# Will this change to a Trainium2 kernel pass its check?

The kernel runs 3 model parts in a row (ast, sdxl, stablelm) on the 8 cores of one Trainium2 chip. It is written with Tile and Bass and kept as a source tree under src/, which a build step joins into one file. The check builds it, runs it in the instruction-level simulator with the race detector on, and compares the outputs with a reference. The source before the change passes.

## The change

~~~diff
--- a/src/ast/config.py
+++ b/src/ast/config.py
@@ -1,9 +1,10 @@
-from src.common.shapes import CORES, PART
+from src.common.quad import AXES, FOUR
+from src.common.shapes import PART
 LAYERS = 2
 WIDTH = 768
 COLS = WIDTH // PART
 WHOLE = 1
-HIDDEN = 3072 // CORES // PART
+HIDDEN = 3072 // FOUR // PART
 WARM, WARM_UP, WARM_OUT, WARM_NORM, WARM_SUM = (12, 0), 13, 6, 8, 8
 GATHER_WAVES = 3
 EPS = "eps5"
@@ -16,8 +17,8 @@
     "ast_b_k": (None, PAIR),
     "ast_w_v": (None, None, PAIR),
     "ast_b_v": (None, PAIR),
-    "ast_w_up": (None, None, ALL),
-    "ast_b_up": (None, ALL),
-    "ast_w_down": (None, ALL, None),
+    "ast_w_up": (None, None, AXES),
+    "ast_b_up": (None, AXES),
+    "ast_w_down": (None, AXES, None),
 }
 
--- a/src/ast/mlp.py
+++ b/src/ast/mlp.py
@@ -3,19 +3,19 @@
 from src.common import mlp
 from src.common.banks import Banks
 from src.common.follow import Follow
-from src.common.gathered import Gathered
+from src.common.quad import Quad
 from src.common.products import Job
 from src.common.section import Section
 from src.common.shapes import PART
 from src.common.shares import Shares
 def follow(env, i, cols):
-    columns = Gathered(env, f"a{i}.2", cfg.COLS, cfg.GATHER_WAVES)
+    columns = Quad(env, f"a{i}.2", cfg.COLS, cfg.GATHER_WAVES)
     at = i * cfg.COLS
     return Follow(env, env.tile("a.x")[:], env.tile(f"a{i}.n2")[:], "work1", cfg.EPS, columns.mine, columns.size, lambda k: cols.col("g_m", at + k), lambda k: cols.col("b_m", at + k))
 def gather(env, i):
-    Gathered(env, f"a{i}.2", cfg.COLS, cfg.GATHER_WAVES).send()
+    Quad(env, f"a{i}.2", cfg.COLS, cfg.GATHER_WAVES).send()
 def forward(env, i, cols):
-    source, shares = Gathered(env, f"a{i}.2", cfg.COLS, cfg.GATHER_WAVES), Shares(env, f"a{i}", WAVES)
+    source, shares = Quad(env, f"a{i}.2", cfg.COLS, cfg.GATHER_WAVES), Shares(env, f"a{i}", WAVES)
     weight = env.tile(f"a{i}.wup")
     with Section(env, f"a{i}_mlp") as s:
         banks = Banks(env)
@@ -23,8 +23,7 @@
         hidden = mlp.Hidden(s, banks, env.tile(f"a{i}.hid"))
         jobs = []
         for m in range(cfg.HIDDEN):
-            bank = mlp.PAIRS[m]
-            jobs.append(Job(weight, slice(m * PART, (m + 1) * PART), bank, hidden.gelu(m, bank, cols.col("b_up", i * cfg.HIDDEN + m))))
+            jobs.append(Job(weight, slice(m * PART, (m + 1) * PART), m, hidden.gelu(m, m, cols.col("b_up", i * cfg.HIDDEN + m))))
         mlp.up(s, banks, source, cfg.COLS, jobs)
         mlp.down(s, banks, hidden, env.tile(f"a{i}.wdown"), cfg.HIDDEN, shares, cfg.HIDDEN)
 def send(env, i):
--- a/src/ast/plan.py
+++ b/src/ast/plan.py
@@ -1,5 +1,5 @@
 from src.ast import config as cfg
-from src.common import columns, gathered, shares
+from src.common import columns, gathered, quad, shares
 from src.common.arena import Buffer
 from src.common.heads import HALF
 from src.common.shapes import BF16, CORES, F32, HEAD, PART, SHARD
@@ -23,8 +23,8 @@
         Buffer(f"{a}.mf", [HEAD, CORES, 2, HALF], BF16, f"{a}.qkv", f"{a}.out"),
         Buffer(f"{a}.ms", [HEAD, CORES, HALF], BF16, f"{a}.qkv", f"{a}.out"),
         Buffer(f"{a}.n2", [SHARD, cfg.WIDTH], BF16, f"{a}.out", f"{a}.mnorm"),
-        *gathered.buffers(f"{a}.2", cfg.COLS, cfg.GATHER_WAVES, SHARD, f"{a}.out", f"{a}.up", f"{a}.qkv"),
-        Buffer(f"{a}.hid", [PART, cfg.HIDDEN, CORES * SHARD], BF16, f"{a}.up", f"{a}.up"),
+        *quad.buffers(f"{a}.2", cfg.COLS, cfg.GATHER_WAVES, f"{a}.out", f"{a}.up", f"{a}.qkv"),
+        Buffer(f"{a}.hid", [PART, cfg.HIDDEN, quad.TOKENS], BF16, f"{a}.up", f"{a}.up"),
         *shares.buffers(a, WAVES, f"{a}.mnorm", f"{a}.sum"),
     ]
 def buffers():
--- a/src/common/exchange.py
+++ b/src/common/exchange.py
@@ -2,6 +2,7 @@
 from concourse.libnrt import CoreAddress, get_dma_mask_from_physical, logical_to_physical_core_id
 from src.common.shapes import CORES
 EVERYONE = [list(range(CORES))]
+PEERS = {1: 0x000F, 2: 0x03F0, 3: 0xFC00}
 class Exchange:
     def __init__(self, env):
         self.env, self.last, self.sent = env, None, 0
@@ -19,6 +20,20 @@
         self.send([[pair] for pair in pairs], "repeat", "R p f -> S p R f")
     def swap(self, waves, settle=False):
         self.send(waves, "rearrange", "R p S f -> S p R f", settle)
+    def among_four(self, waves):
+        tc, targets = self.env.tc, [dst[:, 1:, :] for dst, _ in waves]
+        self.sent += 1
+        with tc.collective(replica_groups=EVERYONE, shared_outs=targets, sems=len(waves), stream=("four", self.sent)) as group:
+            for arm in tc.SwitchCoreId([mybir.EngineType.Pool]):
+                here = arm.logical - arm.logical % CORES
+                for arrived, (dst, source) in zip(group.sems, waves):
+                    for k, engines in PEERS.items():
+                        there = logical_to_physical_core_id(here + (arm.logical % CORES ^ k), arm.node_id_4)
+                        assert engines & get_dma_mask_from_physical(arm.pa.phys, there) == engines
+                        core = CoreAddress.from_physical(there)
+                        group.remote_dma(dst[:, k, :], source(k), remote_sem=arrived, pid=core.pnc, routing_id=core.rid, dma_engine_mask=engines)
+            for arrived, target in zip(group.sems, targets):
+                self.last = group.wait_inc(arrived, sum(engines.bit_count() for engines in PEERS.values()), acquire=[target])
     def on_first(self, work):
         for arm in self.env.tc.SwitchCoreId([mybir.EngineType.SP]):
             if arm.logical % CORES == 0:
--- a/src/common/mlp.py
+++ b/src/common/mlp.py
@@ -1,43 +1,42 @@
 from src.common import products
-from src.common.products import Job, pair, wide
+from src.common.products import Job
+from src.common.quad import FOUR, TOKENS
 from src.common.shapes import ACT, ALU, PART, SHARD
-PAIRS = (0, 2, 4, 6)
+BANKS = 8
 class Hidden:
     def __init__(self, s, banks, tile):
         self.s, self.env, self.banks, self.tile, self.ready = s, s.env, banks, tile, {}
     def block(self, m):
-        return wide(self.tile[:, m, :])
+        return self.tile[:, m, :]
     def gelu(self, m, bank, bias):
         def done(made):
-            token = self.s.do("act", self.env.nc.scalar.activation, self.block(m), pair(self.banks, bank, slice(0, PART)), ACT.Gelu_apprx_tanh, bias=bias, needs=(made,))
+            token = self.s.do("act", self.env.nc.scalar.activation, self.block(m), self.banks.flat(bank)[:, :TOKENS], ACT.Gelu_apprx_tanh, bias=bias, needs=(made,))
             self.ready[m] = (token,)
-            self.banks.release(bank, 2, token)
+            self.banks.release(bank, 1, token)
         return done
     def gate(self, m, bank, bias):
         def done(made):
             here, nc = self.block(m), self.env.nc
             needs = (made, *self.ready[m])
-            token = self.s.do("dve", nc.vector.scalar_tensor_tensor, out=here, in0=pair(self.banks, bank, slice(0, PART)), scalar=bias, in1=here, op0=ALU.add, op1=ALU.mult, needs=needs)
+            token = self.s.do("dve", nc.vector.scalar_tensor_tensor, out=here, in0=self.banks.flat(bank)[:, :TOKENS], scalar=bias, in1=here, op0=ALU.add, op1=ALU.mult, needs=needs)
             self.ready[m] = (token,)
-            self.banks.release(bank, 2, token)
+            self.banks.release(bank, 1, token)
         return done
 def up(s, banks, source, depth, jobs):
-    for first in range(0, len(jobs), len(PAIRS)):
+    for first in range(0, len(jobs), BANKS):
         rounds = [range(depth)] if first else source.rounds()
-        products.run(s, banks, source.group, jobs[first : first + len(PAIRS)], rounds, begun=None if first else s.env.stream.signal)
+        products.run(s, banks, source.tokens, jobs[first : first + BANKS], rounds, begun=None if first else s.env.stream.signal, pieces=1)
 def down(s, banks, hidden, weight, depth, shares, turn):
     env = s.env
     env.nc.scalar.preload_act_table_set(SOFTMAX_TABLE)
-    def moving(k, i):
-        return hidden.tile[:, k, i * products.PIECE : (i + 1) * products.PIECE]
     for c in range(sum(shares.waves)):
-        bank = PAIRS[(turn + c) % len(PAIRS)]
-        dst = shares.part(c).rearrange("p (i s) t -> p i s t", i=2)
-        def done(made, bank=bank, dst=dst, c=c):
-            src = pair(banks, bank, slice(0, PART)).rearrange("p i (s t) -> p i s t", t=SHARD)
+        bank = (turn + c) % BANKS
+        def done(made, bank=bank, c=c):
+            src = banks.flat(bank)[:, :TOKENS].rearrange("p (s t) -> p s t", t=SHARD)
             engine, copy = (("dve", env.nc.vector.tensor_copy), ("act", env.nc.scalar.copy))[c % 2]
-            token = s.do(engine, copy, dst, src, needs=(made,))
-            banks.release(bank, 2, token)
-        products.run(s, banks, moving, [Job(weight, slice(c * PART, (c + 1) * PART), bank, done)], [range(depth)], lambda k: hidden.ready[k])
+            banks.release(bank, 1, s.do(engine, copy, shares.part(c), src, needs=(made,)))
+        job = Job(weight, slice(c * PART, (c + 1) * PART), bank, done)
+        products.run(s, banks, lambda k, _: hidden.block(k), [job], [range(depth)], lambda k: hidden.ready[k], pieces=1)
 SOFTMAX_TABLE = "natural_log_exp_and_others"
+assert TOKENS == FOUR * SHARD
 
--- a/src/common/products.py
+++ b/src/common/products.py
@@ -6,16 +6,16 @@
     def __init__(self, weight, cols, bank, done):
         self.weight, self.cols, self.bank, self.done = weight, cols, bank, done
         self.rows = cols.stop - cols.start
-def run(s, banks, moving, jobs, rounds, ready=lambda k: (), beside=iter(()), begun=None):
+def run(s, banks, moving, jobs, rounds, ready=lambda k: (), beside=iter(()), begun=None, pieces=2):
     for part in rounds:
         last = part is rounds[-1]
         for job in jobs:
-            for i in (0, 1):
+            for i in range(pieces):
                 out = banks.flat(job.bank + i)[: job.rows, :PIECE]
                 for k in part:
                     begin, end = part is rounds[0] and k == part[0], last and k == part[-1]
                     needs = (*ready(k), *(banks.needs(job.bank + i) if begin else ()))
-                    made = s.matmul(out, job.weight[:, k, job.cols], moving(k, i), begin, end, needs, end and i == 1)
+                    made = s.matmul(out, job.weight[:, k, job.cols], moving(k, i), begin, end, needs, end and i == pieces - 1)
                     if begun and last:
                         begun = begun()
                 for other in itertools.islice(beside, 1):
--- /dev/null
+++ b/src/common/quad.py
@@ -0,0 +1,33 @@
+from src.common.arena import Buffer
+from src.common.shapes import BF16, PART, SHARD
+FOUR = 4
+TOKENS = FOUR * SHARD
+AXES = ("core_b", "hbm")
+def buffers(tag, cols, waves, first, last, free):
+    size = cols // waves
+    return [
+        b
+        for i in range(waves)
+        for b in (
+            Buffer(f"{tag}.qs{i}", [PART, size, SHARD], BF16, first, last),
+            Buffer(f"{tag}.q{i}", [PART, FOUR, size, SHARD], BF16, free, last),
+        )
+    ]
+class Quad:
+    def __init__(self, env, tag, cols, waves):
+        self.env, self.size, self.waves = env, cols // waves, waves
+        assert self.size * waves == cols
+        self.sent = [env.tile(f"{tag}.qs{i}") for i in range(waves)]
+        self.all = [env.tile(f"{tag}.q{i}") for i in range(waves)]
+    def mine(self, k):
+        return self.sent[k // self.size][:, k % self.size, :]
+    def send(self):
+        pairs = [(dst[:].rearrange("p s k t -> p s (k t)"), src[:].rearrange("p k t -> p (k t)")) for dst, src in zip(self.all, self.sent)]
+        self.env.exchange.among_four([(dst, lambda k, src=src: src) for dst, src in pairs])
+        for dst, src in pairs:
+            self.env.nc.vector.tensor_copy(dst[:, 0, :], src)
+    def rounds(self):
+        return [range(at, at + self.size) for at in range(0, self.size * self.waves, self.size)]
+    def tokens(self, k, _):
+        return self.all[k // self.size][:, :, k % self.size, :]
+
--- a/src/common/shares.py
+++ b/src/common/shares.py
@@ -1,15 +1,16 @@
 from src.common.arena import Buffer
 from src.common.banks import Banks
+from src.common.quad import FOUR
 from src.common.section import Section
-from src.common.shapes import ALU, BF16, CORES, PART, SHARD
+from src.common.shapes import ALU, BF16, PART, SHARD
 PER_BANK = 4
 def buffers(tag, waves, first, last):
     return [
         b
         for i, n in enumerate(waves)
         for b in (
-            Buffer(f"{tag}.part{i}", [PART, CORES, n, SHARD], BF16, first, last),
-            Buffer(f"{tag}.shares{i}", [PART, CORES * n * SHARD], BF16, first, last),
+            Buffer(f"{tag}.part{i}", [PART, FOUR * n * SHARD], BF16, first, last),
+            Buffer(f"{tag}.shares{i}", [PART, FOUR * n * SHARD], BF16, first, last),
         )
     ]
 class Shares:
@@ -20,33 +21,29 @@
     def part(self, c):
         for tile, n in zip(self.parts, self.waves):
             if c < n:
-                return tile[:, :, c, :]
+                return tile[:].rearrange("p (s c t) -> p s c t", c=n, t=SHARD)[:, :, c, :]
             c -= n
-    def wave(self, c):
-        return next(i for i in range(len(self.waves)) if c < sum(self.waves[: i + 1]))
     def send(self):
-        flat, waves = "p s c t -> p s (c t)", []
-        for dst, src in zip(self.shares, self.parts):
-            waves.append([(dst[:].rearrange("p (s f) -> p s f", s=CORES), src[:].rearrange(flat))])
-        self.env.exchange.swap(waves)
+        by_slot = "p (s f) -> p s f"
+        pairs = [(dst[:].rearrange(by_slot, s=FOUR), src[:].rearrange(by_slot, s=FOUR)) for dst, src in zip(self.shares, self.parts)]
+        self.env.exchange.among_four([(dst, lambda k, src=src: src[:, k, :]) for dst, src in pairs])
     def add(self, x, bias, follow, warm):
         env = self.env
         with Section(env, f"{self.tag}_sum") as s:
             banks, at, bank = Banks(env), 0, 0
             follow.begin(s, banks)
             s.warm(banks.flat(0), warm[0])
-            for tile, n in zip(self.shares, self.waves):
+            for part, tile, n in zip(self.parts, self.shares, self.waves):
                 for first in range(0, n, PER_BANK):
                     count = min(PER_BANK, n - first)
                     width = count * PART
                     out, here = banks.flat(bank)[:, :width], x[:, at : at + width]
                     s.matmul(out, env.tile("ones")[:1, :], bias[:, at : at + width], stop=False)
                     for j in range(count):
-                        starts = [(r * n + first + j) * SHARD for r in (CORES - 1, *range(CORES - 1))]
-                        pairs = [(tile[:, start : min(start + PART, tile.shape[1])], env.tile("ident")[:]) for start in starts]
-                        for i, (lhs, rhs) in enumerate(pairs):
-                            last = i == CORES - 1 and j == count - 1
-                            made = s.matmul(out[: lhs.shape[1], j * PART : (j + 1) * PART], lhs, rhs, False, last, mark=last)
+                        for r in (*range(FOUR - 1, 0, -1), 0):
+                            start, src = (r * n + first + j) * SHARD, tile if r else part
+                            lhs, last = src[:, start : min(start + PART, src.shape[1])], r == 0 and j == count - 1
+                            made = s.matmul(out[: lhs.shape[1], j * PART : (j + 1) * PART], lhs, env.tile("ident")[:], False, last, mark=last)
                     token = s.do("dve", env.nc.vector.tensor_tensor, out=here, in0=here, in1=out[:SHARD], op=ALU.add, needs=(made,))
                     follow.added(at, width, token)
                     at, bank = at + width, bank + 1
--- a/src/sdxl/config.py
+++ b/src/sdxl/config.py
@@ -1,4 +1,5 @@
-from src.common.shapes import CORES, HEAD, PART
+from src.common.quad import AXES, FOUR
+from src.common.shapes import HEAD, PART
 WIDTH = 1280
 NEXT_WIDTH = 2048
 COLS = WIDTH // PART
@@ -6,7 +7,7 @@
 MEM_COLS = 2048 // PART
 WHOLE = 2
 MINE = (WHOLE + 1) * HEAD
-HIDDEN = 5120 // CORES // PART
+HIDDEN = 5120 // FOUR // PART
 WARM, WARM_UP, WARM_OUT, WARM_NORM, WARM_SUM = 3, 11, 6, 8, 8
 GATHER_WAVES = 5
 EPS = "eps5"
@@ -14,10 +15,10 @@
 SHARDING = {
     **{f"sdxl_w_{n}": (None, PAIR) for n in ("q", "k", "v")},
     **{f"sdxl_w_{n}": (None, ALL) for n in ("ck", "cv")},
-    "sdxl_w_gate": (None, ALL),
-    "sdxl_b_gate": (ALL,),
-    "sdxl_w_up": (None, ALL),
-    "sdxl_b_up": (ALL,),
-    "sdxl_w_down": (ALL, None),
+    "sdxl_w_gate": (None, AXES),
+    "sdxl_b_gate": (AXES,),
+    "sdxl_w_up": (None, AXES),
+    "sdxl_b_up": (AXES,),
+    "sdxl_w_down": (AXES, None),
 }
 
--- a/src/sdxl/layer.py
+++ b/src/sdxl/layer.py
@@ -5,7 +5,8 @@
         ("s.wckv", lambda: weights.cross_memory(env)),
         ("s.wqkv", lambda: weights.qkv(env)),
         ("s.wof", lambda: weights.out(env)),
-        *((f"s.w{n}", lambda n=n: weights.plain(env, n)) for n in ("cq", "co", "gate", "up", "down")),
+        *((f"s.w{n}", lambda n=n: weights.plain(env, n)) for n in ("cq", "co", "down")),
+        *((f"s.w{n}{h}", lambda n=n, h=h: weights.half(env, n, h)) for h in (0, 1) for n in ("gate", "up")),
     ]
 def first_norm(env, cols):
     return attention.follow(env, cols, (env.tile("a.x")[:], env.tile("y0")[:]))
--- a/src/sdxl/mlp.py
+++ b/src/sdxl/mlp.py
@@ -1,7 +1,7 @@
 from src.common import mlp
 from src.common.banks import Banks
 from src.common.follow import Follow
-from src.common.gathered import Gathered
+from src.common.quad import Quad
 from src.common.products import Job
 from src.common.section import Section
 from src.common.shapes import PART
@@ -9,22 +9,21 @@
 from src.sdxl import config as cfg
 from src.sdxl.plan import WAVES
 def follow(env, cols):
-    columns = Gathered(env, "s.2", cfg.COLS, cfg.GATHER_WAVES)
+    columns = Quad(env, "s.2", cfg.COLS, cfg.GATHER_WAVES)
     return Follow(env, env.tile("s.x")[:], env.tile("s.n2")[:], "work0", cfg.EPS, columns.mine, columns.size, lambda k: cols.col("g_m", k), lambda k: cols.col("b_m", k))
 def gather(env):
-    Gathered(env, "s.2", cfg.COLS, cfg.GATHER_WAVES).send()
+    Quad(env, "s.2", cfg.COLS, cfg.GATHER_WAVES).send()
 def forward(env, cols):
-    source, shares = Gathered(env, "s.2", cfg.COLS, cfg.GATHER_WAVES), Shares(env, "s", WAVES)
-    gate, lin = env.tile("s.wgate"), env.tile("s.wup")
+    source, shares = Quad(env, "s.2", cfg.COLS, cfg.GATHER_WAVES), Shares(env, "s", WAVES)
+    per = cfg.HIDDEN // 2
     with Section(env, "s_mlp") as s:
         banks = Banks(env)
         s.warm(banks.flat(0), cfg.WARM_UP)
-        hidden = mlp.Hidden(s, banks, env.tile("s.hid"))
-        jobs = []
+        hidden, jobs = mlp.Hidden(s, banks, env.tile("s.hid")), []
         for m in range(cfg.HIDDEN):
-            at, columns = mlp.PAIRS[2 * m % 4], slice(m * PART, (m + 1) * PART)
-            jobs.append(Job(gate, columns, at, hidden.gelu(m, at, cols.col("b_gate", m))))
-            jobs.append(Job(lin, columns, at + 2, hidden.gate(m, at + 2, cols.col("b_up", m))))
+            bank, columns = 2 * m % mlp.BANKS, slice(m % per * PART, (m % per + 1) * PART)
+            jobs.append(Job(env.tile(f"s.wgate{m // per}"), columns, bank, hidden.gelu(m, bank, cols.col("b_gate", m))))
+            jobs.append(Job(env.tile(f"s.wup{m // per}"), columns, bank + 1, hidden.gate(m, bank + 1, cols.col("b_up", m))))
         mlp.up(s, banks, source, cfg.COLS, jobs)
         mlp.down(s, banks, hidden, env.tile("s.wdown"), cfg.HIDDEN, shares, 2 * cfg.HIDDEN)
 def send(env):
--- a/src/sdxl/plan.py
+++ b/src/sdxl/plan.py
@@ -1,4 +1,4 @@
-from src.common import columns, gathered, shares
+from src.common import columns, gathered, quad, shares
 from src.common.arena import Buffer
 from src.common.heads import HALF
 from src.common.shapes import BF16, CORES, F32, HEAD, PART, SHARD
@@ -41,17 +41,17 @@
         Buffer("s.wqkv", [PART, cfg.COLS, 3 * cfg.MINE], BF16, "a1.up", "s.qkv"),
         Buffer("s.wof", [PART, CORES, cfg.WIDTH], BF16, "s.qkv", "s.out"),
         Buffer("s.wos", [HEAD, CORES // 2, cfg.WIDTH], BF16, "s.qkv", "s.out"),
-        Buffer("s.wgate", [PART, cfg.COLS, cfg.HIDDEN * PART], BF16, "s.out", "s.up"),
-        Buffer("s.wup", [PART, cfg.COLS, cfg.HIDDEN * PART], BF16, "s.out", "s.up"),
-        Buffer("s.wdown", [PART, cfg.HIDDEN, cfg.WIDTH], BF16, "s.out", "s.up"),
+        *(Buffer(f"s.wgate{h}", [PART, cfg.COLS, cfg.HIDDEN // 2 * PART], BF16, stage, "s.up") for h, stage in enumerate(("s.out", "s.cross"))),
+        *(Buffer(f"s.wup{h}", [PART, cfg.COLS, cfg.HIDDEN // 2 * PART], BF16, stage, "s.up") for h, stage in enumerate(("s.out", "s.cross"))),
+        Buffer("s.wdown", [PART, cfg.HIDDEN, cfg.WIDTH], BF16, "s.up", "s.up"),
         Buffer("s.n1", [SHARD, cfg.WIDTH], BF16, "a1.sum", "s.norm"),
         *gathered.buffers("s.1", cfg.COLS, cfg.GATHER_WAVES, SHARD, "a1.sum", "s.qkv", "a1.mnorm"),
         *(Buffer(f"s.mu{u}", [HEAD, CORES, HALF], BF16, "s.qkv", "s.out") for u in range(2 * cfg.WHOLE + 1)),
         Buffer("s.mf", [PART, CORES, 2, HALF], BF16, "s.attn", "s.out"),
         Buffer("s.ms", [HEAD, CORES, HALF], BF16, "s.attn", "s.out"),
         Buffer("s.n2", [SHARD, cfg.WIDTH], BF16, "s.cout", "s.mnorm"),
-        *gathered.buffers("s.2", cfg.COLS, cfg.GATHER_WAVES, SHARD, "s.cout", "s.up", "s.cross"),
-        Buffer("s.hid", [PART, cfg.HIDDEN, CORES * SHARD], BF16, "s.up", "s.up"),
+        *quad.buffers("s.2", cfg.COLS, cfg.GATHER_WAVES, "s.cout", "s.up", "s.cross"),
+        Buffer("s.hid", [PART, cfg.HIDDEN, quad.TOKENS], BF16, "s.up", "s.up"),
         *shares.buffers("s", WAVES, "s.mnorm", "s.sum"),
         Buffer("y1", [SHARD, cfg.NEXT_WIDTH], BF16, "s.sum", "s.publish"),
         Buffer("y1.all", [SHARD, CORES - 1, cfg.WIDTH], BF16, "s.sum", "l.attn"),
--- a/src/sdxl/weights.py
+++ b/src/sdxl/weights.py
@@ -25,6 +25,9 @@
     return [(by_pair[0], view[:size]), (by_pair[1], view[size + HEAD :]), (env.tile("s.wos")[:], view[size : size + HEAD])]
 def plain(env, name):
     return [(env.tile(f"s.w{name}")[:], env.ins[f"sdxl_w_{name}"].rearrange(BY_BLOCK, p=PART))]
+def half(env, name, h):
+    width = cfg.HIDDEN // 2 * PART
+    return [(env.tile(f"s.w{name}{h}")[:], env.ins[f"sdxl_w_{name}"].rearrange(BY_BLOCK, p=PART)[:, :, h * width : (h + 1) * width])]
 class Vectors(Columns):
     def __init__(self, env):
         super().__init__(env, "s", COLUMNS)
~~~

## Review

The diff moves the MLP exchanges from Exchange.swap and its siblings to a new among_four with its own stream name, in src/common/exchange.py. What do the existing send and its waits do with streams, semaphores, acquire targets and the source tiles that the new routine would have to match?

~~~text
$ cat -n src/common/exchange.py | sed -n '1,60p'
1	from concourse import mybir
2	from concourse.libnrt import CoreAddress, get_dma_mask_from_physical, logical_to_physical_core_id
3	from src.common.shapes import CORES
4	EVERYONE = [list(range(CORES))]
5	class Exchange:
6	    def __init__(self, env):
7	        self.env, self.last, self.sent = env, None, 0
8	    def send(self, waves, kind, pattern, settle=False):
9	        tc = self.env.tc
10	        targets = [dst for wave in waves for dst, _ in wave]
11	        with tc.collective(replica_groups=EVERYONE, shared_outs=targets, sems=len(waves)) as group:
12	            for i, (arrived, wave) in enumerate(zip(group.sems, waves)):
13	                count = 0
14	                for dst, src in wave:
15	                    count += group.remote_dma_broadcast_einops(dst, src, remote_sem=arrived, **{kind: pattern})
16	                held = settle and i == len(waves) - 1
17	                self.last = group.wait_inc(arrived, count, acquire=[dst for dst, _ in wave], block_collective=held)
18	    def gather(self, pairs):
19	        self.send([[pair] for pair in pairs], "repeat", "R p f -> S p R f")
20	    def swap(self, waves, settle=False):
21	        self.send(waves, "rearrange", "R p S f -> S p R f", settle)
22	    def on_first(self, work):
23	        for arm in self.env.tc.SwitchCoreId([mybir.EngineType.SP]):
24	            if arm.logical % CORES == 0:
25	                work(self.env.nc.sync)
26	    def to_first(self, pairs):
27	        tc, targets = self.env.tc, [dst for dst, _ in pairs]
28	        self.sent += 1
29	        with (
30	            tc.issue_after(self.last.ins),
31	            tc.collective(replica_groups=EVERYONE, shared_outs=targets, sems=len(pairs), stream=("first", self.sent)) as group,
32	        ):
33	            for arm in tc.SwitchCoreId([mybir.EngineType.Pool]):
34	                rank = arm.logical % CORES
35	                chip = [logical_to_physical_core_id(arm.logical - rank + r, arm.node_id_4) for r in range(CORES)]
36	                masks = [get_dma_mask_from_physical(core, chip[0]) for core in chip]
37	                first = CoreAddress.from_physical(chip[0])
38	                if not rank:
39	                    group.wait_entry_barrier(synchronizes=[])
40	                for arrived, (dst, src) in zip(group.sems, pairs):
41	                    if rank:
42	                        group.remote_dma(dst[:, rank - 1, :], src, remote_sem=arrived, pid=first.pnc, routing_id=first.rid, dma_engine_mask=masks[rank])
43	                    else:
44	                        group.wait_inc(arrived, sum(mask.bit_count() for mask in masks[1:]), acquire=[dst])
~~~

send uses the default stream, acquires each wave's targets and takes the count from remote_dma_broadcast_einops; among_four uses a separate stream per send, and to_first holds an explicit wait_entry_barrier. Following tc.collective, wait_inc and shared_outs from these lines: where does the library set the entry barrier, stream order and semaphore reuse?

~~~text
$ grep -rnE 'def collective|def wait_inc|def remote_dma|wait_entry_barrier|block_collective|shared_outs|def SwitchCoreId|def get_dma_mask_from_physical' lib/concourse
(library or docs, not printed)
~~~

wait_inc and its entry rules lie in lib/concourse/tile.py near 600-810, and get_dma_mask_from_physical in lib/concourse/libnrt.py:702; barriers stay open. From the diff, s.wdown moves to stage s.up but precedes gate and up in layer.py, while mlp.up signals a stream: which lines define stages, load order, signals and mesh axes?

~~~text
$ grep -rnE 's\.cross"|signal|stream|ALL =|PAIR =|core_b|SHARD =|PIECE =|TOKENS|class Section|class Banks|class Arena|mlp_weights|\.loads\(|a1\.up"' src
src/main.py:12:from src.common.stream import Stream
src/main.py:39:        env.exchange, env.stream = Exchange(env), Stream(env)
src/main.py:47:        schedule.run(env, work, [*ast_layer.loads(env), *sdxl_layer.loads(env), *stablelm_layer.loads(env)])
src/sdxl/config.py:13:PAIR, ALL = ("core_a", "core_b"), ("core_a", "core_b", "hbm")
src/sdxl/layer.py:22:        "s.cross": lambda: cross.attend(env),
src/sdxl/plan.py:17:        Buffer("s.ck", [HEAD + 1, 2, cfg.COLS, cfg.MEM], BF16, "s.heads", "s.cross"),
src/sdxl/plan.py:18:        Buffer("s.cv", [PART, 2 * cfg.COLS, HEAD + 1], BF16, "s.heads", "s.cross"),
src/sdxl/plan.py:23:        Buffer("s.wcq", [PART, cfg.COLS, cfg.WIDTH], BF16, "s.qkv", "s.cross"),
src/sdxl/plan.py:25:        Buffer("s.cn", [SHARD, cfg.WIDTH], BF16, "s.out", "s.cross"),
src/sdxl/plan.py:26:        Buffer("s.ch", [PART, cfg.COLS, SHARD], BF16, "s.out", "s.cross"),
src/sdxl/plan.py:27:        Buffer("s.cq", [HEAD + 1, 2, pairs, SHARD], BF16, "s.cross", "s.cross"),
src/sdxl/plan.py:28:        Buffer("s.cneg", [SHARD, 2 * pairs], BF16, "s.cross", "s.cross"),
src/sdxl/plan.py:29:        Buffer("s.cp", [PART, 2, pairs, SHARD], BF16, "s.cross", "s.cross"),
src/sdxl/plan.py:30:        Buffer("s.crinv", [SHARD, 2 * pairs], F32, "s.cross", "s.cross"),
src/sdxl/plan.py:31:        Buffer("s.cmix", [SHARD, 2 * pairs, HEAD], BF16, "s.cross", "s.cross"),
src/sdxl/plan.py:32:        *(Buffer(f"s.cm{h}", [PART, cfg.COLS // 2, SHARD], BF16, "s.cross", "s.cout") for h in (0, 1)),
src/sdxl/plan.py:41:        Buffer("s.wqkv", [PART, cfg.COLS, 3 * cfg.MINE], BF16, "a1.up", "s.qkv"),
src/sdxl/plan.py:53:        *gathered.buffers("s.2", cfg.COLS, cfg.GATHER_WAVES, SHARD, "s.cout", "s.up", "s.cross"),
src/sdxl/attention.py:26:        products.run(s, banks, source.group, [job(0, 4), job(1, 6), job(2, 2)], source.rounds(), begun=env.stream.signal)
src/sdxl/weights.py:36:        env.stream.load("s_vectors", self.loads + rows, env.stream.signals)
src/schedule.py:3:    + ["a1.norm", "s.memory", "a1.qkv", "a1.attn", "a1.out", "a1.mnorm", "a1.up", "a1.down", "a1.sum"]
src/schedule.py:4:    + ["s.norm", "s.heads", "l.tables", "s.qkv", "s.attn", "s.out", "a.publish", "s.cross", "s.cout", "s.mnorm", "s.up", "s.down", "s.sum"]
src/schedule.py:11:        before = env.stream.signals
src/schedule.py:16:                    env.stream.load(name.replace(".", "_"), make(), env.stream.signals if env.stream.signals > before else 0)
src/common/products.py:4:PIECE = GROUP * SHARD
src/common/section.py:12:class Section:
src/common/units.py:3:from src.common.shapes import ACT, ALU, AXIS, BF16, F32, HEAD, PART, TOKENS
src/common/units.py:6:BLOCKS, CUTS = TOKENS // PART, UNIT // PART
src/common/units.py:27:        s, u, half, bank = self.s, self.units[i], TOKENS // 2, (CUTS * i + b) % 2 * 2
src/common/arena.py:40:class Arena:
src/common/banks.py:4:class Banks:
src/common/stream.py:4:        self.env, self.turn, self.signals = env, 0, 0
src/common/stream.py:5:        self.ring = [env.tc.alloc_semaphore(f"stream{i}") for i in range(RING)]
src/common/stream.py:6:        self.go = env.tc.alloc_semaphore("stream_go")
src/common/stream.py:7:    def signal(self):
src/common/stream.py:9:        self.signals += 1
src/common/mlp.py:27:        products.run(s, banks, source.group, jobs[first : first + len(PAIRS)], rounds, begun=None if first else s.env.stream.signal)
src/common/rows.py:19:                env.stream.signal()
src/common/env.py:8:        self.arena = self.exchange = self.stream = None
src/common/exchange.py:31:            tc.collective(replica_groups=EVERYONE, shared_outs=targets, sems=len(pairs), stream=("first", self.sent)) as group,
(74 lines in all)
~~~

Those lines showed PAIR and ALL in src/sdxl/config.py:13, the stage order in src/schedule.py, and a load that takes stream.signals only if they rose in its stage; the mesh order stayed unshown. From that hit: in what stage and list order is each weight load issued, and when does its go count apply?

~~~text
$ cat -n src/schedule.py | sed -n '1,40p'
1	STAGES = (
2	    ["setup", "a0.norm", "a.vectors", "a0.qkv", "a0.attn", "s.vectors", "l.vectors", "a0.out", "a0.mnorm", "a0.up", "a0.down", "s.columns", "a0.sum"]
3	    + ["a1.norm", "s.memory", "a1.qkv", "a1.attn", "a1.out", "a1.mnorm", "a1.up", "a1.down", "a1.sum"]
4	    + ["s.norm", "s.heads", "l.tables", "s.qkv", "s.attn", "s.out", "a.publish", "s.cross", "s.cout", "s.mnorm", "s.up", "s.down", "s.sum"]
5	    + ["l.norm", "s.publish", "l.qkv", "l.attn", "l.out", "l.end"]
6	)
7	FIRST, LAST = STAGES[0], STAGES[-1]
8	def run(env, work, loads):
9	    assert set(work) == set(STAGES), set(work) ^ set(STAGES)
10	    for stage in STAGES:
11	        before = env.stream.signals
12	        with env.nc.named_scope(stage):
13	            work[stage]()
14	            for name, make in loads:
15	                if env.arena.buffers[name].first == stage:
16	                    env.stream.load(name.replace(".", "_"), make(), env.stream.signals if env.stream.signals > before else 0)
~~~

src/schedule.py passes env.stream.signals to stream.load, whose class the last hits placed in src/common/stream.py with a ring of semaphores and stream_go. How does signal increment stream_go, what does load wait for on its queue, and can a ring semaphore be reached by another load's increments?

~~~text
$ cat -n src/common/stream.py | sed -n '1,50p'
1	RING = 8
2	class Stream:
3	    def __init__(self, env):
4	        self.env, self.turn, self.signals = env, 0, 0
5	        self.ring = [env.tc.alloc_semaphore(f"stream{i}") for i in range(RING)]
6	        self.go = env.tc.alloc_semaphore("stream_go")
7	    def signal(self):
8	        self.env.nc.tensor.sem_inc(self.go, 1)
9	        self.signals += 1
10	    def load(self, name, loads, behind):
11	        queue, arrived = self.env.nc.sync, self.ring[self.turn % RING]
12	        self.turn += 1
13	        tiles = {view.tensor.name: self.env.arena.by_tensor[view.tensor.name] for view, _ in loads}
14	        with self.env.tc.tile_critical(name="load_" + name, done={(arrived, 16 * len(loads)): [t[:] for t in tiles.values()]}):
15	            if behind:
16	                queue.wait_ge(self.go, behind)
17	            for view, source in loads:
18	                queue.dma_start(out=view, in_=source).then_inc(arrived, 16)
~~~

The schedule runs a stage's work first and only afterwards issues loads whose Buffer.first is that stage; the stream adds a go wait before dma_start when behind is nonzero and hands out ring semaphores by turn. Because s.wdown now begins at s.up, which function in src/sdxl/layer.py is that stage's work, and does it include mlp.down?

~~~text
$ cat -n src/sdxl/layer.py | sed -n '1,40p'
1	from src.common import publish
2	from src.sdxl import attention, config as cfg, cross, memory, mlp, weights
3	def loads(env):
4	    return [
5	        ("s.wckv", lambda: weights.cross_memory(env)),
6	        ("s.wqkv", lambda: weights.qkv(env)),
7	        ("s.wof", lambda: weights.out(env)),
8	        *((f"s.w{n}", lambda n=n: weights.plain(env, n)) for n in ("cq", "co", "gate", "up", "down")),
9	    ]
10	def first_norm(env, cols):
11	    return attention.follow(env, cols, (env.tile("a.x")[:], env.tile("y0")[:]))
12	def stages(env, cols, next_norm):
13	    return {
14	        "s.vectors": lambda: cols.load(),
15	        "s.columns": lambda: cols.turn(),
16	        "s.memory": lambda: memory.make(env),
17	        "s.heads": lambda: memory.spread(env),
18	        "s.norm": lambda: (attention.gather(env), enter(env, env.tile("y0"))),
19	        "s.qkv": lambda: attention.attend(env),
20	        "s.attn": lambda: attention.send(env),
21	        "s.out": lambda: attention.out(env, cols),
22	        "s.cross": lambda: cross.attend(env),
23	        "s.cout": lambda: cross.out(env, cols),
24	        "s.mnorm": lambda: mlp.gather(env),
25	        "s.up": lambda: mlp.forward(env, cols),
26	        "s.down": lambda: mlp.send(env),
27	        "s.sum": lambda: mlp.add(env, next_norm()),
28	        "s.publish": lambda: publish.rows(env, env.outs[1], env.tile("y1")[:, : cfg.WIDTH], env.tile("y1.all")[:]),
29	    }
30	def enter(env, before):
31	    x, width = env.tile("s.x"), before.shape[1]
32	    env.nc.vector.tensor_copy(x[:, :width], before[:])
33	    env.nc.vector.tensor_copy(x[:, width:], before[:, : cfg.WIDTH - width])
~~~

The layer's stage table, together with s.wdown's first stage in src/sdxl/plan.py and the order in src/schedule.py, decides whether s.wdown is loaded behind its reader. The class Arena was placed at src/common/arena.py:40 by the earlier search: how does it place buffers by first and last, does it release or check them, and does a tile alias earlier ones?

~~~text
$ cat -n src/common/arena.py | sed -n '1,80p'
1	from src.common.shapes import F32
2	ALIGN = 64
3	class Buffer:
4	    def __init__(self, name, shape, dtype, first, last):
5	        self.name, self.shape, self.dtype = name, shape, dtype
6	        self.first, self.last = first, last
7	        size = 4 if dtype == F32 else 2
8	        for n in shape[1:]:
9	            size *= n
10	        self.bytes = -(-size // ALIGN) * ALIGN
11	        self.offset = None
12	def place(buffers, stages):
13	    number = {s: i for i, s in enumerate(stages)}
14	    spans = {b.name: (number[b.first], number[b.last]) for b in buffers}
15	    length = {name: hi - lo for name, (lo, hi) in spans.items()}
16	    orders = (
17	        lambda b: (-length[b.name], -b.bytes),
18	        lambda b: (-b.bytes, -length[b.name]),
19	        lambda b: -b.bytes * (length[b.name] + 1),
20	        lambda b: (length[b.name] < len(stages) // 2, -b.bytes),
21	        lambda b: (length[b.name] < len(stages) // 2, spans[b.name][0], -b.bytes),
22	        lambda b: (length[b.name] < len(stages) // 4, -b.bytes, spans[b.name][0]),
23	    )
24	    key = min(orders, key=lambda key: fit(sorted(buffers, key=key), spans))
25	    return fit(sorted(buffers, key=key), spans)
26	def fit(ordered, spans):
27	    done, top = [], 0
28	    for b in ordered:
29	        lo, hi = spans[b.name]
30	        busy = sorted((o.offset, o.offset + o.bytes) for o in done if spans[o.name][0] <= hi and lo <= spans[o.name][1])
31	        at = 0
32	        for start, end in busy:
33	            if at + b.bytes <= start:
34	                break
35	            at = max(at, end)
36	        b.offset = at
37	        done.append(b)
38	        top = max(top, at + b.bytes)
39	    return top
40	class Arena:
41	    def __init__(self, tc, stack, buffers, stages, limit):
42	        used = place(buffers, stages)
43	        assert used <= limit, f"SBUF plan takes {used} of {limit} bytes per partition"
44	        self.used, self.buffers, self.live = used, {b.name: b for b in buffers}, {}
45	        assert len(self.buffers) == len(buffers)
46	        self.by_tensor, self.turn = {}, dict.fromkeys(GROUPS, 0)
47	        self.pool = stack.enter_context(tc.sbuf_pool(name="arena", bufs=1))
48	        self.psum_pool = stack.enter_context(tc.psum_pool(name="banks", bufs=1))
49	    def known(self, tile):
50	        self.by_tensor[tile[:].tensor.name] = tile
51	        return tile
52	    def tile(self, name):
53	        if name not in self.live:
54	            b = self.buffers[name]
55	            self.live[name] = self.known(self.pool.tile(b.shape, b.dtype, name=name.replace(".", "_"), offset=b.offset))
56	        return self.live[name]
57	    def banks(self, first, shape, dtype=F32):
58	        return self.known(self.psum_pool.tile(shape, dtype, name=f"bank{first}", offset=first * BANK_BYTES))
59	    def psum(self, group, shape, dtype=F32):
60	        firsts = GROUPS[group]
61	        self.turn[group] += 1
62	        return self.banks(firsts[self.turn[group] % len(firsts)], shape, dtype)
63	BANK_BYTES = 2048
64	GROUPS = {"wide": (0, 2), "one": (4, 5, 6, 7)}
~~~

layer.py:25 makes s.up call mlp.forward, whose diff hunk ends with mlp.down reading s.wdown, and arena.py:52-56 allocates a tile at first use; thus that read precedes the load from schedule.py:14-16. From the diff's Section: does it declare reads to Tile, and would an undeclared earlier write be refused or run?

~~~text
$ cat -n src/common/section.py | sed -n '1,70p'
1	ENGINES = ("pe", "act", "dve", "pool")
2	class Token:
3	    def __init__(self, engine, value):
4	        self.engine, self.value = engine, value
5	class Semaphores:
6	    def __init__(self, env, sets=2):
7	        self.sets = [{e: env.tc.alloc_semaphore(f"section{i}_{e}") for e in ENGINES} for i in range(sets)]
8	        self.turn = 0
9	    def take(self):
10	        self.turn += 1
11	        return self.sets[self.turn % len(self.sets)]
12	class Section:
13	    def __init__(self, env, name):
14	        self.env, self.name, self.sems = env, name, env.semaphores.take()
15	        nc = env.nc
16	        self.queues = {"pe": nc.tensor, "act": nc.scalar, "dve": nc.vector, "pool": nc.gpsimd}
17	        self.count, self.seen, self.tiles = dict.fromkeys(ENGINES, 0), {}, {}
18	        self.last = {e: {} for e in ENGINES}
19	        self.open = {e: set() for e in ENGINES}
20	    def __enter__(self):
21	        self.done = {}
22	        self.body = self.env.tc.tile_critical(name=self.name, done=self.done)
23	        self.body.__enter__()
24	        return self
25	    def __exit__(self, *error):
26	        assert error[0] or not any(self.open.values()), f"{self.name}: the last matmul does not count"
27	        for engine in ENGINES:
28	            for name, value in self.last[engine].items():
29	                self.done.setdefault((self.sems[engine], value), []).append(self.tiles[name][:])
30	            if self.count[engine]:
31	                self.done.setdefault((self.sems[engine], self.count[engine]), [])
32	        return self.body.__exit__(*error)
33	    def need(self, engine, *tokens):
34	        for token in tokens:
35	            if token is not None and self.seen.get((engine, token.engine), 0) < token.value:
36	                self.queues[engine].wait_ge(self.sems[token.engine], token.value)
37	                self.seen[engine, token.engine] = token.value
38	    def touch(self, engine, aps):
39	        for ap in aps:
40	            name = getattr(getattr(ap, "tensor", None), "name", None)
41	            if name in self.env.arena.by_tensor:
42	                self.tiles[name] = self.env.arena.by_tensor[name]
43	                self.open[engine].add(name)
44	    def mark(self, engine, instruction):
45	        instruction.then_inc(self.sems[engine], 1)
46	        self.count[engine] += 1
47	        for name in self.open[engine]:
48	            self.last[engine][name] = self.count[engine]
49	        self.open[engine].clear()
50	        return Token(engine, self.count[engine])
51	    def do(self, engine, call, *args, needs=(), **kwargs):
52	        if engine == "pool" and self.count[engine]:
53	            needs = (*needs, Token(engine, self.count[engine]))
54	        self.need(engine, *needs)
55	        self.touch(engine, (*args, *kwargs.values()))
56	        return self.mark(engine, call(*args, **kwargs))
57	    def matmul(self, out, lhs, rhs, start=True, stop=True, needs=(), mark=False):
58	        self.need("pe", *needs)
59	        self.touch("pe", (out, lhs, rhs))
60	        instruction = self.env.nc.tensor.matmul(out, lhsT=lhs, rhs=rhs, start=start, stop=stop)
61	        return self.mark("pe", instruction) if mark else None
62	    def accumulate(self, out, pairs, needs=(), start=True, stop=True, mark=True):
63	        last, token = len(pairs) - 1, None
64	        for i, (lhs, rhs) in enumerate(pairs):
65	            token = self.matmul(out, lhs, rhs, start and i == 0, stop and i == last, needs if i == 0 else (), mark and i == last)
66	        return token
67	    def warm(self, out, count, needs=()):
68	        zeros = self.env.tile("zeros")
69	        for i in range(count):
70	            self.matmul(out, zeros[:, : out.shape[0]], zeros[:, : out.shape[1]], needs=needs, mark=i == count - 1)
~~~

The arena asserts a byte limit and hands tiles to Tile at fixed offsets without checking that they were written. From pool.tile in arena.py and the read of s.wdown ahead of its load: where do the library's Tile or simulator report reads of unwritten or reused memory, at build or at run?

~~~text
$ grep -rnE '[Uu]ninitiali[sz]ed|[Uu]nwritten|never (been )?written|before (it is|any|being) writ|no writer|without a (prior )?write|read.before.writ' lib/concourse
(library or docs, not printed)
~~~

arena.py:12-43 fits lifetimes into a byte limit, and the diff doubles the gate and up bytes, while the hidden tile keeps its size, with twice the blocks at half the tokens. From its hunks in the sdxl plan: which buffers are live together at s.cross and s.up, and which unloaded weights or exchanged tiles share these stages?

~~~text
$ cat -n src/sdxl/plan.py | sed -n '1,62p'
1	from src.common import columns, gathered, shares
2	from src.common.arena import Buffer
3	from src.common.heads import HALF
4	from src.common.shapes import BF16, CORES, F32, HEAD, PART, SHARD
5	from src.sdxl import config as cfg
6	COLUMNS = 6 * cfg.COLS + 2 * cfg.HIDDEN
7	WAVES = (4, 3, 2, 1)
8	def memory():
9	    each = cfg.WIDTH // CORES
10	    return [
11	        Buffer("s.wckv", [PART, cfg.MEM_COLS, 2 * each], BF16, "a0.up", "s.memory"),
12	        Buffer("s.memr", [PART, cfg.MEM_COLS * PART], BF16, "a0.up", "s.memory"),
13	        Buffer("s.mem", [PART, cfg.MEM_COLS, PART], BF16, "s.memory", "s.memory"),
14	        Buffer("s.kv", [PART, 2 * each], BF16, "s.memory", "a1.qkv"),
15	        Buffer("s.keys", [PART, CORES, each], BF16, "a0.up", "s.heads"),
16	        Buffer("s.values", [PART, CORES, each], BF16, "a0.up", "s.heads"),
17	        Buffer("s.ck", [HEAD + 1, 2, cfg.COLS, cfg.MEM], BF16, "s.heads", "s.cross"),
18	        Buffer("s.cv", [PART, 2 * cfg.COLS, HEAD + 1], BF16, "s.heads", "s.cross"),
19	    ]
20	def cross():
21	    pairs = cfg.WIDTH // PART
22	    return [
23	        Buffer("s.wcq", [PART, cfg.COLS, cfg.WIDTH], BF16, "s.qkv", "s.cross"),
24	        Buffer("s.wco", [PART, cfg.COLS, cfg.WIDTH], BF16, "s.out", "s.cout"),
25	        Buffer("s.cn", [SHARD, cfg.WIDTH], BF16, "s.out", "s.cross"),
26	        Buffer("s.ch", [PART, cfg.COLS, SHARD], BF16, "s.out", "s.cross"),
27	        Buffer("s.cq", [HEAD + 1, 2, pairs, SHARD], BF16, "s.cross", "s.cross"),
28	        Buffer("s.cneg", [SHARD, 2 * pairs], BF16, "s.cross", "s.cross"),
29	        Buffer("s.cp", [PART, 2, pairs, SHARD], BF16, "s.cross", "s.cross"),
30	        Buffer("s.crinv", [SHARD, 2 * pairs], F32, "s.cross", "s.cross"),
31	        Buffer("s.cmix", [SHARD, 2 * pairs, HEAD], BF16, "s.cross", "s.cross"),
32	        *(Buffer(f"s.cm{h}", [PART, cfg.COLS // 2, SHARD], BF16, "s.cross", "s.cout") for h in (0, 1)),
33	    ]
34	def buffers():
35	    return [
36	        *columns.buffers("s", COLUMNS, "s.vectors", "s.columns", "s.sum"),
37	        *(Buffer(f"s.{n}", [1, cfg.WIDTH], BF16, "s.vectors", "s.sum") for n in ("bo", "bco", "bdown")),
38	        *memory(),
39	        *cross(),
40	        Buffer("s.x", [SHARD, cfg.WIDTH], F32, "s.norm", "s.sum"),
41	        Buffer("s.wqkv", [PART, cfg.COLS, 3 * cfg.MINE], BF16, "a1.up", "s.qkv"),
42	        Buffer("s.wof", [PART, CORES, cfg.WIDTH], BF16, "s.qkv", "s.out"),
43	        Buffer("s.wos", [HEAD, CORES // 2, cfg.WIDTH], BF16, "s.qkv", "s.out"),
44	        Buffer("s.wgate", [PART, cfg.COLS, cfg.HIDDEN * PART], BF16, "s.out", "s.up"),
45	        Buffer("s.wup", [PART, cfg.COLS, cfg.HIDDEN * PART], BF16, "s.out", "s.up"),
46	        Buffer("s.wdown", [PART, cfg.HIDDEN, cfg.WIDTH], BF16, "s.out", "s.up"),
47	        Buffer("s.n1", [SHARD, cfg.WIDTH], BF16, "a1.sum", "s.norm"),
48	        *gathered.buffers("s.1", cfg.COLS, cfg.GATHER_WAVES, SHARD, "a1.sum", "s.qkv", "a1.mnorm"),
49	        *(Buffer(f"s.mu{u}", [HEAD, CORES, HALF], BF16, "s.qkv", "s.out") for u in range(2 * cfg.WHOLE + 1)),
50	        Buffer("s.mf", [PART, CORES, 2, HALF], BF16, "s.attn", "s.out"),
51	        Buffer("s.ms", [HEAD, CORES, HALF], BF16, "s.attn", "s.out"),
52	        Buffer("s.n2", [SHARD, cfg.WIDTH], BF16, "s.cout", "s.mnorm"),
53	        *gathered.buffers("s.2", cfg.COLS, cfg.GATHER_WAVES, SHARD, "s.cout", "s.up", "s.cross"),
54	        Buffer("s.hid", [PART, cfg.HIDDEN, CORES * SHARD], BF16, "s.up", "s.up"),
55	        *shares.buffers("s", WAVES, "s.mnorm", "s.sum"),
56	        Buffer("y1", [SHARD, cfg.NEXT_WIDTH], BF16, "s.sum", "s.publish"),
57	        Buffer("y1.all", [SHARD, CORES - 1, cfg.WIDTH], BF16, "s.sum", "l.attn"),
58	    ]
~~~

Section.touch collects tiles as done entries; Section does not list earlier writers, so Tile's own record decides. The library hits named check_uninitialized_reads in bass_interp_rust.pyi:453-465, a setting that is on by default and under which a read of unwritten or foreign bytes raises; no build refusal was found, and full SBUF use stays uncomputed. What do the docs say about a tile read before its writer?

~~~text
$ grep -rnE '[Uu]ninit|unwritten|program order|before (it|its|the) (is |was )?(writ|load)|not (yet )?(been )?written|never written|tile_critical|entry barrier|another tensor' docs
(library or docs, not printed)
~~~

The search pointed to docs/trainium-docs/programming-models/02-tile.md: lines 86-89 on users of tiles and on pools, and lines 118-140 on critical bodies; it showed no rule on a tile read before its writer. Reading there: what does a tile_critical section wait for on its tiles, and does a later section feed an earlier one?

~~~text
$ cat -n docs/trainium-docs/programming-models/02-tile.md | sed -n '84,150p'
(library or docs, not printed)
~~~

The page's example of a section with done= showed Tile adding the wait for an earlier write of a tile that the body reads; the lines read gave no refusal for a tile without a writer. Remaining open are the SBUF byte limit, mesh order, engine masks and entry barriers of among_four. Does the check stop at the first read of s.wdown by mlp.down?

## Verdict

1. The change replaces eight-way MLP exchanges by among_four, splits gate and up, and moves s.wdown's first stage from s.out to s.up (src/sdxl/plan.py:46).
2. Before, schedule.py:10-16 issued the s.wdown load after s.out's work, several stages ahead of s.up. Section operands are tiles of by_tensor, and stream.load names its tile in done=, so the later section could wait for that load.
3. Now s.up's work runs first (schedule.py:13). layer.py:25 makes it mlp.forward, which contains both mlp.up and mlp.down. mlp.down's matmuls read s.wdown. Only afterwards does schedule.py:14-16 call stream.load for s.wdown. arena.py:52-56 allocates the tile lazily at that first use, so the missing load does not stop allocation there.
4. The load comes after its reader in traced order, so the read has no earlier load of s.wdown to wait for; Tile likely orders the load behind the read. The load's go wait at stream.py:15-16 is met by PE signals made in mlp.up, so that wait closes no cycle.
5. The matmul therefore reads bytes that are unwritten or belong to an earlier tile, which the simulator likely rejects; a build refusal is not excluded.
6. Open: the SBUF limit at arena.py:43, the core_b/hbm mesh order, the PEERS masks and count, the entry barrier and stream order of among_four, and slot reuse. These weigh less because no line read makes them fire.

Forecast: bad read.

## The check

~~~text
tile_stack_ast_sdxl_stablelm.py: 47 modules, 1858 lines
E   concourse.bass_interp.WorkerFailure: Worker process crashed during simulation: 1 (exit code 1), 2 (exit code 1), 3 (exit code 1), 4 (exit code 1), 5 (exit code 1), 6 (exit code 1), 7 (exit code 1), 8 (exit code 1)
E   Worker 1 raised RuntimeError: Attempt to read data for sbuf tensor s_wdown_30005 (id: 183) accessed memory that's potentially conflicting with
E     - s_wcq_20721 (debug: Some(OpDebugInfo(OpDebugInfoData { op_name: None, tensorizer_id: None, filename: Some("tile_stack_ast_sdxl_stablelm.py"), lineno: Some(77), bass_funcname: Some("common_arena__Arena.tile"), kernel_name: Some("test_tile_stack_ast_sdxl_stablelm:timed_kernel/s.qkv"), 
E     - s_n2_21874 (debug: Some(OpDebugInfo(OpDebugInfoData { op_name: None, tensorizer_id: None, filename: Some("tile_stack_ast_sdxl_stablelm.py"), lineno: Some(77), bass_funcname: Some("common_arena__Arena.tile"), kernel_name: Some("test_tile_stack_ast_sdxl_stablelm:timed_kernel/s.cout"), 
E    [len(self.mem_ids) = 219]
E   caused by RuntimeError: in instruction I-30008: OpDebugInfo(OpDebugInfoData { op_name: None, tensorizer_id: None, filename: Some("tile_stack_ast_sdxl_stablelm.py"), lineno: Some(147), bass_funcname: Some("common_section__Section.matmul"), kernel_name: Some("test_tile_stack_ast_sdxl_stablelm:timed_kernel/s.up"), 
E   (The other workers' errors are in this exception's `raised`, and on stderr.)
1 failed
~~~

## Finding the cause

The run stopped in s.up on a matmul reading s_wdown whose bytes were last written through s_wcq and s_n2, as the missing earlier load implies. A new first stage must fit in the arena of src/common/arena.py: which buffers begin or remain live at s.cross, s.cout, s.mnorm and s.up in the plans?

~~~text
$ grep -rnE '"s\.(cross|cout|mnorm|up|down|sum)"|"a\.publish"|"l\.[a-z]+"\)|limit|Arena\(' src
src/main.py:38:        env.arena = Arena(tc, stack, all_buffers(), STAGES, SBUF_BYTES)
src/sdxl/layer.py:23:        "s.cross": lambda: cross.attend(env),
src/sdxl/layer.py:24:        "s.cout": lambda: cross.out(env, cols),
src/sdxl/layer.py:25:        "s.mnorm": lambda: mlp.gather(env),
src/sdxl/layer.py:26:        "s.up": lambda: mlp.forward(env, cols),
src/sdxl/layer.py:27:        "s.down": lambda: mlp.send(env),
src/sdxl/layer.py:28:        "s.sum": lambda: mlp.add(env, next_norm()),
src/sdxl/plan.py:17:        Buffer("s.ck", [HEAD + 1, 2, cfg.COLS, cfg.MEM], BF16, "s.heads", "s.cross"),
src/sdxl/plan.py:18:        Buffer("s.cv", [PART, 2 * cfg.COLS, HEAD + 1], BF16, "s.heads", "s.cross"),
src/sdxl/plan.py:23:        Buffer("s.wcq", [PART, cfg.COLS, cfg.WIDTH], BF16, "s.qkv", "s.cross"),
src/sdxl/plan.py:24:        Buffer("s.wco", [PART, cfg.COLS, cfg.WIDTH], BF16, "s.out", "s.cout"),
src/sdxl/plan.py:25:        Buffer("s.cn", [SHARD, cfg.WIDTH], BF16, "s.out", "s.cross"),
src/sdxl/plan.py:26:        Buffer("s.ch", [PART, cfg.COLS, SHARD], BF16, "s.out", "s.cross"),
src/sdxl/plan.py:27:        Buffer("s.cq", [HEAD + 1, 2, pairs, SHARD], BF16, "s.cross", "s.cross"),
src/sdxl/plan.py:28:        Buffer("s.cneg", [SHARD, 2 * pairs], BF16, "s.cross", "s.cross"),
src/sdxl/plan.py:29:        Buffer("s.cp", [PART, 2, pairs, SHARD], BF16, "s.cross", "s.cross"),
src/sdxl/plan.py:30:        Buffer("s.crinv", [SHARD, 2 * pairs], F32, "s.cross", "s.cross"),
src/sdxl/plan.py:31:        Buffer("s.cmix", [SHARD, 2 * pairs, HEAD], BF16, "s.cross", "s.cross"),
src/sdxl/plan.py:32:        *(Buffer(f"s.cm{h}", [PART, cfg.COLS // 2, SHARD], BF16, "s.cross", "s.cout") for h in (0, 1)),
src/sdxl/plan.py:36:        *columns.buffers("s", COLUMNS, "s.vectors", "s.columns", "s.sum"),
src/sdxl/plan.py:37:        *(Buffer(f"s.{n}", [1, cfg.WIDTH], BF16, "s.vectors", "s.sum") for n in ("bo", "bco", "bdown")),
src/sdxl/plan.py:40:        Buffer("s.x", [SHARD, cfg.WIDTH], F32, "s.norm", "s.sum"),
src/sdxl/plan.py:44:        *(Buffer(f"s.wgate{h}", [PART, cfg.COLS, cfg.HIDDEN // 2 * PART], BF16, stage, "s.up") for h, stage in enumerate(("s.out", "s.cross"))),
src/sdxl/plan.py:45:        *(Buffer(f"s.wup{h}", [PART, cfg.COLS, cfg.HIDDEN // 2 * PART], BF16, stage, "s.up") for h, stage in enumerate(("s.out", "s.cross"))),
src/sdxl/plan.py:46:        Buffer("s.wdown", [PART, cfg.HIDDEN, cfg.WIDTH], BF16, "s.up", "s.up"),
src/sdxl/plan.py:52:        Buffer("s.n2", [SHARD, cfg.WIDTH], BF16, "s.cout", "s.mnorm"),
src/sdxl/plan.py:53:        *quad.buffers("s.2", cfg.COLS, cfg.GATHER_WAVES, "s.cout", "s.up", "s.cross"),
src/sdxl/plan.py:54:        Buffer("s.hid", [PART, cfg.HIDDEN, quad.TOKENS], BF16, "s.up", "s.up"),
src/sdxl/plan.py:55:        *shares.buffers("s", WAVES, "s.mnorm", "s.sum"),
src/sdxl/plan.py:56:        Buffer("y1", [SHARD, cfg.NEXT_WIDTH], BF16, "s.sum", "s.publish"),
src/sdxl/plan.py:57:        Buffer("y1.all", [SHARD, CORES - 1, cfg.WIDTH], BF16, "s.sum", "l.attn"),
src/schedule.py:4:    + ["s.norm", "s.heads", "l.tables", "s.qkv", "s.attn", "s.out", "a.publish", "s.cross", "s.cout", "s.mnorm", "s.up", "s.down", "s.sum"]
src/common/arena.py:41:    def __init__(self, tc, stack, buffers, stages, limit):
src/common/arena.py:43:        assert used <= limit, f"SBUF plan takes {used} of {limit} bytes per partition"
src/ast/layer.py:11:        "a.publish": lambda: publish.rows(env, env.outs[0], env.tile("y0")[:], env.tile("y0.all")[:]),
src/ast/plan.py:38:        Buffer("y0", [SHARD, cfg.WIDTH], BF16, "a1.sum", "a.publish"),
src/ast/plan.py:39:        Buffer("y0.all", [SHARD, CORES - 1, cfg.WIDTH], BF16, "a.publish", "s.cross"),
src/stablelm/causal.py:10:        self.mask, self.ident = s.env.tile("l.mask"), s.env.tile("ident")
src/stablelm/project.py:29:        at, weight = "kqv".index(kind) * cfg.MINE + j * PART, self.env.tile("l.wqkv")
src/stablelm/project.py:35:        bias, scale = (self.cols.col("b_k", j), 1.0) if kind == "k" else (env.tile("l.qbias")[:, j : j + 1], SCALE)
(82 lines in all)
~~~

Sizes decide whether an earlier stage fits, and the changed tree is now in src/. From the Buffer shapes in src/sdxl/plan.py: what are SHARD, CORES, HEAD, PART and the configuration counts that enter the byte sums?

~~~text
$ grep -rnE '^(PART|SHARD|CORES|HEAD|TOKENS|FOUR|WIDTH|COLS|MEM|MEM_COLS|HIDDEN|HALF|NEXT_WIDTH|WAVES|LIMIT|PAIRS|PART, ).*=|SHARD.*=.*[0-9]' src
src/sdxl/cross.py:33:            env.nc.tensor.matmul(scores[:SHARD, j, :], lhsT=q[:HEAD, n % 2, n // 2, :], rhs=key(env, n)[:HEAD], start=True, stop=True)
src/sdxl/cross.py:55:    sums = out[:SHARD, :, : PER * (HEAD + 1)].rearrange("p i (j e) -> p i j e", e=HEAD + 1)
src/sdxl/config.py:3:WIDTH = 1280
src/sdxl/config.py:4:NEXT_WIDTH = 2048
src/sdxl/config.py:5:COLS = WIDTH // PART
src/sdxl/config.py:6:MEM = 128
src/sdxl/config.py:7:MEM_COLS = 2048 // PART
src/sdxl/config.py:10:HIDDEN = 5120 // FOUR // PART
src/sdxl/config.py:15:SHARDING = {
src/sdxl/plan.py:7:WAVES = (4, 3, 2, 1)
src/common/shapes.py:2:CORES = 8
src/common/shapes.py:3:PART = 128
src/common/shapes.py:4:TOKENS = 768
src/common/shapes.py:5:SHARD = TOKENS // CORES
src/common/shapes.py:6:HEAD = 64
src/common/heads.py:5:HALF = SHARD // 2
src/common/quad.py:3:FOUR = 4
src/common/quad.py:4:TOKENS = FOUR * SHARD
src/ast/config.py:4:WIDTH = 768
src/ast/config.py:5:COLS = WIDTH // PART
src/ast/config.py:7:HIDDEN = 3072 // FOUR // PART
src/ast/config.py:12:SHARDING = {
src/ast/plan.py:8:WAVES = (2, 2, 2)
src/stablelm/config.py:2:WIDTH = 2048
src/stablelm/config.py:3:COLS = WIDTH // PART
src/stablelm/config.py:4:TOKENS = 320
src/stablelm/config.py:6:HEADS = 32 // CORES
src/stablelm/config.py:13:SHARDING = {
~~~

The first search was cut at forty of eighty-two lines, so stablelm's buffers stayed unshown; the constants give SHARD 96 by 768 over 8, making s.wcq and s.wdown equal in bytes, 10 times 1280 times 2. From the cut stablelm part: which of its buffers begin at s.cross, s.cout, s.mnorm or s.up?

~~~text
$ grep -rnE 'Buffer\(|buffers\(' src/stablelm
src/stablelm/plan.py:12:        Buffer("l.angles", [PART, 2, len(ROWS), cfg.TURNED // 2], BF16, "l.vectors", "l.tables"),
src/stablelm/plan.py:13:        Buffer("l.turned", [cfg.TURNED // 2, 2, cfg.TOKENS], BF16, "l.tables", "l.tables"),
src/stablelm/plan.py:14:        Buffer("l.raw", [PART, 2 * PART + 2], F32, "l.vectors", "l.tables"),
src/stablelm/plan.py:15:        Buffer("l.masks", [PART, 2, PART], F32, "l.vectors", "l.tables"),
src/stablelm/plan.py:16:        Buffer("l.pick", [cfg.TURNED // 2, PART], BF16, "l.tables", "l.tables"),
src/stablelm/plan.py:17:        Buffer("l.rotate", [PART, PART], BF16, "l.tables", "l.qkv"),
src/stablelm/plan.py:18:        Buffer("l.mask", [PART, 2, PART], BF16, "l.tables", "l.qkv"),
src/stablelm/plan.py:19:        Buffer("l.odd.raw", [SHARD, WINDOW + PART], F32, "l.vectors", "l.tables"),
src/stablelm/plan.py:20:        Buffer("l.odd", [SHARD, WINDOW + PART], BF16, "l.tables", "l.out"),
src/stablelm/plan.py:21:        Buffer("l.cos", [PART, cfg.TOKENS], BF16, "l.tables", "l.qkv"),
src/stablelm/plan.py:22:        Buffer("l.sin", [PART, cfg.TOKENS], BF16, "l.tables", "l.qkv"),
src/stablelm/plan.py:24:def buffers():
src/stablelm/plan.py:26:        *columns.buffers("l", COLUMNS, "l.vectors", "l.tables", "l.qkv"),
src/stablelm/plan.py:28:        Buffer("l.n", [SHARD, cfg.WIDTH], BF16, "s.sum", "l.norm"),
src/stablelm/plan.py:29:        *gathered.buffers("l", cfg.COLS, cfg.GATHER_WAVES, cfg.SENT, "s.sum", "l.qkv", "s.down"),
src/stablelm/plan.py:30:        Buffer("l.back", [SHARD, CORES, cfg.MINE], BF16, "s.sum", "l.out"),
src/stablelm/plan.py:31:        Buffer("l.wqkv", [PART, cfg.COLS, 3 * cfg.MINE], BF16, "s.up", "l.qkv"),
src/stablelm/plan.py:32:        Buffer("l.wo", [PART, cfg.COLS, cfg.MINE], BF16, "s.up", "l.out"),
src/stablelm/plan.py:33:        *(Buffer(f"l.flat{i}", [PART, cfg.TOKENS], BF16, "l.qkv", "l.qkv") for i in range(4)),
src/stablelm/plan.py:34:        *(Buffer(f"l.{n}{i}", [PART, cfg.TOKENS], BF16, "l.qkv", "l.qkv") for i in range(4) for n in ("straight", "crossed")),
src/stablelm/plan.py:35:        Buffer("l.qbias", [PART, 2], F32, "l.tables", "l.qkv"),
src/stablelm/plan.py:36:        *(Buffer(f"l.m{i}", [PART, cfg.TOKENS], BF16, "l.qkv", "l.out") for i in range(cfg.MINE // PART)),
src/stablelm/plan.py:37:        *(Buffer(f"l.mall{i}", [PART, CORES, cfg.TOKENS], BF16, "s.sum", "l.out") for i in range(cfg.MINE // PART)),
src/stablelm/plan.py:38:        *(Buffer(f"l.y{b}", [PART, cfg.MINE], BF16, "l.out", "l.end") for b, _ in enumerate(ROWS)),
src/stablelm/plan.py:39:        *(Buffer(f"l.yall{b}", [PART, CORES - 1, cfg.MINE], BF16, "s.sum", "l.end") for b, _ in enumerate(ROWS)),
~~~

The stablelm plan shows what competes for bytes; the limit SBUF_BYTES is passed at src/main.py:38, and work or constant buffers were not printed. Following main.py's all_buffers: what is the limit, and which shared or signalling buffers outside the three plans are live in the same stages?

~~~text
$ grep -rnE 'SBUF_BYTES|def all_buffers|Buffer\("|Buffer\(f"work|signal\(|Buffer\(n,|FIRST, LAST' src
src/main.py:13:from src.schedule import FIRST, LAST, STAGES
src/main.py:22:SBUF_BYTES = 212_800
src/main.py:25:def all_buffers():
src/main.py:27:        *consts.buffers(FIRST, LAST),
src/main.py:28:        *heads.buffers(FIRST, LAST),
src/main.py:29:        *units.buffers(FIRST, LAST),
src/main.py:30:        *(Buffer(f"work{i}", [PART, WORK], F32, FIRST, LAST) for i in (0, 1)),
src/main.py:38:        env.arena = Arena(tc, stack, all_buffers(), STAGES, SBUF_BYTES)
src/sdxl/plan.py:11:        Buffer("s.wckv", [PART, cfg.MEM_COLS, 2 * each], BF16, "a0.up", "s.memory"),
src/sdxl/plan.py:12:        Buffer("s.memr", [PART, cfg.MEM_COLS * PART], BF16, "a0.up", "s.memory"),
src/sdxl/plan.py:13:        Buffer("s.mem", [PART, cfg.MEM_COLS, PART], BF16, "s.memory", "s.memory"),
src/sdxl/plan.py:14:        Buffer("s.kv", [PART, 2 * each], BF16, "s.memory", "a1.qkv"),
src/sdxl/plan.py:15:        Buffer("s.keys", [PART, CORES, each], BF16, "a0.up", "s.heads"),
src/sdxl/plan.py:16:        Buffer("s.values", [PART, CORES, each], BF16, "a0.up", "s.heads"),
src/sdxl/plan.py:17:        Buffer("s.ck", [HEAD + 1, 2, cfg.COLS, cfg.MEM], BF16, "s.heads", "s.cross"),
src/sdxl/plan.py:18:        Buffer("s.cv", [PART, 2 * cfg.COLS, HEAD + 1], BF16, "s.heads", "s.cross"),
src/sdxl/plan.py:23:        Buffer("s.wcq", [PART, cfg.COLS, cfg.WIDTH], BF16, "s.qkv", "s.cross"),
src/sdxl/plan.py:24:        Buffer("s.wco", [PART, cfg.COLS, cfg.WIDTH], BF16, "s.out", "s.cout"),
src/sdxl/plan.py:25:        Buffer("s.cn", [SHARD, cfg.WIDTH], BF16, "s.out", "s.cross"),
src/sdxl/plan.py:26:        Buffer("s.ch", [PART, cfg.COLS, SHARD], BF16, "s.out", "s.cross"),
src/sdxl/plan.py:27:        Buffer("s.cq", [HEAD + 1, 2, pairs, SHARD], BF16, "s.cross", "s.cross"),
src/sdxl/plan.py:28:        Buffer("s.cneg", [SHARD, 2 * pairs], BF16, "s.cross", "s.cross"),
src/sdxl/plan.py:29:        Buffer("s.cp", [PART, 2, pairs, SHARD], BF16, "s.cross", "s.cross"),
src/sdxl/plan.py:30:        Buffer("s.crinv", [SHARD, 2 * pairs], F32, "s.cross", "s.cross"),
src/sdxl/plan.py:31:        Buffer("s.cmix", [SHARD, 2 * pairs, HEAD], BF16, "s.cross", "s.cross"),
src/sdxl/plan.py:40:        Buffer("s.x", [SHARD, cfg.WIDTH], F32, "s.norm", "s.sum"),
src/sdxl/plan.py:41:        Buffer("s.wqkv", [PART, cfg.COLS, 3 * cfg.MINE], BF16, "a1.up", "s.qkv"),
src/sdxl/plan.py:42:        Buffer("s.wof", [PART, CORES, cfg.WIDTH], BF16, "s.qkv", "s.out"),
src/sdxl/plan.py:43:        Buffer("s.wos", [HEAD, CORES // 2, cfg.WIDTH], BF16, "s.qkv", "s.out"),
src/sdxl/plan.py:46:        Buffer("s.wdown", [PART, cfg.HIDDEN, cfg.WIDTH], BF16, "s.up", "s.up"),
src/sdxl/plan.py:47:        Buffer("s.n1", [SHARD, cfg.WIDTH], BF16, "a1.sum", "s.norm"),
src/sdxl/plan.py:50:        Buffer("s.mf", [PART, CORES, 2, HALF], BF16, "s.attn", "s.out"),
src/sdxl/plan.py:51:        Buffer("s.ms", [HEAD, CORES, HALF], BF16, "s.attn", "s.out"),
src/sdxl/plan.py:52:        Buffer("s.n2", [SHARD, cfg.WIDTH], BF16, "s.cout", "s.mnorm"),
src/sdxl/plan.py:54:        Buffer("s.hid", [PART, cfg.HIDDEN, quad.TOKENS], BF16, "s.up", "s.up"),
src/sdxl/plan.py:56:        Buffer("y1", [SHARD, cfg.NEXT_WIDTH], BF16, "s.sum", "s.publish"),
src/sdxl/plan.py:57:        Buffer("y1.all", [SHARD, CORES - 1, cfg.WIDTH], BF16, "s.sum", "l.attn"),
src/schedule.py:7:FIRST, LAST = STAGES[0], STAGES[-1]
src/common/stream.py:7:    def signal(self):
src/common/rows.py:19:                env.stream.signal()
(71 lines in all)
~~~

No stablelm buffer begins at s.cross, s.cout or s.mnorm; l.wqkv and l.wo begin at s.up, and the limit is 212800 bytes at src/main.py:22. At s.cout the 25600 bytes of s.wcq have ended, as many as s.wdown needs. Does a load issued at s.cout cure the read in s.up and still fit?

The message names the s_wdown tensor read by Section.matmul in s.up, on bytes last written through s_wcq and s_n2. The diff line at src/sdxl/plan.py:46 changed s.wdown's first stage from s.out to s.up. src/schedule.py:13-16 runs a stage's work before it issues the loads whose first equals that stage. src/sdxl/layer.py makes s.up run mlp.forward, which includes mlp.down, so the matmuls read s.wdown before stream.load is traced. arena.py:52-56 allocates the tile at that read, on bytes that s.wcq (last s.cross) and s.n2 (last s.mnorm) held before. No load of s.wdown is traced ahead of that read, so it had no write of its own tensor to wait for.

~~~diff
--- a/src/sdxl/plan.py
+++ b/src/sdxl/plan.py
@@ -43,7 +43,7 @@
         Buffer("s.wos", [HEAD, CORES // 2, cfg.WIDTH], BF16, "s.qkv", "s.out"),
         *(Buffer(f"s.wgate{h}", [PART, cfg.COLS, cfg.HIDDEN // 2 * PART], BF16, stage, "s.up") for h, stage in enumerate(("s.out", "s.cross"))),
         *(Buffer(f"s.wup{h}", [PART, cfg.COLS, cfg.HIDDEN // 2 * PART], BF16, stage, "s.up") for h, stage in enumerate(("s.out", "s.cross"))),
-        Buffer("s.wdown", [PART, cfg.HIDDEN, cfg.WIDTH], BF16, "s.up", "s.up"),
+        Buffer("s.wdown", [PART, cfg.HIDDEN, cfg.WIDTH], BF16, "s.cout", "s.up"),
         Buffer("s.n1", [SHARD, cfg.WIDTH], BF16, "a1.sum", "s.norm"),
         *gathered.buffers("s.1", cfg.COLS, cfg.GATHER_WAVES, SHARD, "a1.sum", "s.qkv", "a1.mnorm"),
         *(Buffer(f"s.mu{u}", [HEAD, CORES, HALF], BF16, "s.qkv", "s.out") for u in range(2 * cfg.WHOLE + 1)),
~~~

The load of s.wdown is now traced at s.cout, ahead of its reader in s.up. The arena likely fits, since s.wcq frees 25600 bytes after s.cross and s.wdown takes 25600. The kernel likely passes; what follows s.up has not been seen to run and remains the uncertain part.

~~~text
tile_stack_ast_sdxl_stablelm.py: 47 modules, 1858 lines
Relative error of output 0 in the simulator: 3.856e-03
Relative error of output 1 in the simulator: 4.675e-03
Relative error of output 2 in the simulator: 4.691e-03
1 passed
~~~

## Why

The change moves the first stage of s.wdown in src/sdxl/plan.py from s.out to s.up. src/schedule.py runs a stage's work before it issues the loads whose buffers begin at that stage, and src/sdxl/layer.py makes s.up run mlp.forward, which contains mlp.down. The matmuls of mlp.down are thus traced before the load of the s.wdown that they read. The failing run stopped at a Section.matmul in s.up, where a read of s_wdown met bytes reported as potentially conflicting with s_wcq and s_n2. Setting that one first stage to s.cout, with the rest of the change kept, gave a pass, which isolates the line. In this kernel, s.wdown failed with its first stage equal to the stage whose work reads it, and held with an earlier one: s.out before the change, s.cout after the repair.

Read before the verdict: src/common/exchange.py:1-60, src/schedule.py:1-40, src/common/stream.py:1-50, src/sdxl/layer.py:1-40, src/common/arena.py:1-80, src/common/section.py:1-70, src/sdxl/plan.py:1-62, docs/trainium-docs/programming-models/02-tile.md:84-150.
